# Will this change to a Trainium2 kernel pass its check?

The kernel runs 3 model parts in a row (eva02, sana, gemma270) on the 8 cores of one Trainium2 chip. It is written with Tile and Bass and kept as a source tree under src/, which a build step joins into one file. The check builds it, runs it in the instruction-level simulator with the race detector on, and compares the outputs with a reference. The source before the change passes.

## The change

~~~diff
--- a/src/common/consts.py
+++ b/src/common/consts.py
@@ -16,9 +16,10 @@
         self.ident, self.rot, self.ones = (self.half[:, i, :] for i in range(3))
         self.first = arena.place("first_rows", [128, 128], BF16, "consts", 6528)
         self.eps = {1e-6: self.small[:, 0:1], 1e-5: self.small[:, 1:2]}
-        self.landed = tc.alloc_semaphore("tables")
-    def load(self, queue):
-        queue.dma_start(out=self.full[:], in_=self.nc.inline_tensor(tables(), name="tables")[:, :, :]).then_inc(self.landed, 16)
+        self.landed = [tc.alloc_semaphore(f"tables{i}") for i in range(2)]
+        self.tables = self.nc.inline_tensor(tables(), name="tables")
+    def load(self, queue, i):
+        queue.dma_start(out=self.full[:, i], in_=self.tables[:, i, :]).then_inc(self.landed[i], 16)
     def start(self, s):
         nc = self.nc
         for v, ap in self.eps.items():
@@ -29,9 +30,8 @@
         for p in (0, 64):
             s.dve.sig(nc.vector.memset(self.first[p:p + 1, :], 1.0))
         s.uses(self.first)
-    def cast(self, s):
-        nc = self.nc
-        s.dve.wait_dma(self.landed, 16)
+    def cast(self, s, i):
+        s.dve.wait_dma(self.landed[i], 16)
         s.uses(self.full, self.half, self.small)
-        return s.dve.sig(nc.vector.tensor_copy(self.half[:, 0:2, :], self.full[:]))
+        return s.dve.sig(self.nc.vector.tensor_copy(self.half[:, i], self.full[:, i]))
 
--- a/src/common/env.py
+++ b/src/common/env.py
@@ -4,20 +4,19 @@
 from src.common.rowbias import RowBias
 from src.common.stream import Stream
 from src.common.vectors import Vectors
-NORMS = ("e_a", "e_a2", "e_m", "e_h", "e_p", "s_a", "s_m")
+NORMS = ("e_a0", "e_a1", "e_a2", "e_a3", "e_m", "e_h", "e_p", "s_a", "s_m")
 class Env:
     def __init__(self, tc, arena, ins):
         self.tc, self.arena, self.ins, self.nc = tc, arena, ins, tc.nc
         self.lanes, self.stream, self.consts = Lanes(tc), Stream(tc, arena), Consts(tc, arena)
         e, s, g = (lambda n: ins["eva02_" + n]), (lambda n: ins["sana_" + n]), (lambda n: ins["gemma270_" + n])
-        self.vec_n = Vectors(tc, arena, "vec_n", 3392, [("e_" + n, e(n)) for n in ("g_a", "b_a", "b_q", "b_k", "b_v")])
         self.vec_a = Vectors(tc, arena, "vec_a", 1856, [("e_" + n, e(n)) for n in ("g_m", "b_m", "g_hid", "b_hid")]
                              + [("g_" + n, g(n)) for n in ("g_a", "g_a2", "g_m", "g_m2", "g_qn", "g_kn")] + [("g_" + n, g(n)[0, :]) for n in ("cos", "sin")])
         self.vec_b = Vectors(tc, arena, "vec_b", 2624, [("s_" + n, s(n)) for n in ("g_a", "b_a", "g_m", "b_m", "b_q", "b_mup")], overlap=True)
         self.rows = RowBias(tc, arena, "rows", "rows", 0, 2176, [
             ("e_b_gate", 0, 0, e("b_gate")), ("e_b_up", 32, 0, e("b_up")), ("e_b_o", 64, 0, e("b_o")), ("s_b_o", 64, 1024, s("b_o")), ("e_b_down", 96, 0, e("b_down"))])
         self.normed, self.kv, self.spread = None, None, {}
-        self.sems, self.norms = {}, {n: scratch(arena, n, 4160 + 256 * i) for i, n in enumerate(NORMS)}
+        self.sems, self.norms = {}, {n: scratch(arena, n, 3392 + 256 * i) for i, n in enumerate(NORMS)}
     def sem(self, name):
         if name not in self.sems:
             self.sems[name] = self.tc.alloc_semaphore(name)
--- a/src/eva02/attention.py
+++ b/src/eva02/attention.py
@@ -1,5 +1,5 @@
 from src.eva02.mixing import Mixing
-from src.eva02.own_norm import biases, gains
+from src.eva02.own_norm import biases
 from src.eva02.pairs import Pairs
 from src.eva02.project import K, Q, V, Projections
 from src.eva02.scores import Maxima
@@ -7,47 +7,53 @@
 BEHIND = {1: [(4, 1)], 2: [(5, 0)], 3: [(5, 1), (6, 0)], 4: [(6, 1)], 5: [(7, 0)], 6: [(7, 1)]}
 SCORES = {1: (0, 1), 9: (9, 10), 10: (), 11: (11, 12), 12: (), 13: (13, 14), 14: (), 16: ()}
 PRODUCTS = {9: (8, 9), 10: (), 11: (10, 11), 12: (), 13: (12, 13), 14: (), 15: (14, 15), 16: ()}
-def projections(env, s, t, pr, mx):
-    pr.by_tokens((K, 0))
-    a, b = tables(env, s, t)
+def projections(env, s, t, pr, mx, added):
+    every = range(4)
+    for j in range(2):
+        for i in (K, Q):
+            pr.tokens((i, 0), j)
+    a, b = tables(env, s, t, [(s.dve, added)])
+    for j in range(2, 4):
+        for i in (K, Q):
+            pr.tokens((i, 0), j)
+    pr.read[6], pr.read[7] = b[0:1], b[1:2]
     pr.scale((K, 0), a)
-    pr.finish((Q, 0))
-    pr.read[1], pr.read[3] = b[0:1], b[1:2]
+    pr.scale((Q, 0))
+    pr.tokens((V, 0), 0, 1)
     pr.turn((K, 0))
-    pr.scale((Q, 0))
-    pr.matmuls((K, 1), range(4))
+    pr.tokens((V, 0), 2, 3)
     pr.turn((Q, 0))
-    pr.finish((K, 1), range(4, 8))
-    env.stream.lift("start", s, s.pe, pr.last)
-    mx.pairs.read = {0: pr.read[1], 2: a}
+    mx.pairs.read = {2: a, 0: pr.read[0] + pr.read[1]}
     for u in ((K, 0), (Q, 0)):
         s.pe.wait(*pr.turned[u])
     mx.unit(0, 0, 2)
+    pr.tokens((K, 1), *every)
+    mx.unit(1, 0, 0)
     pr.scale((K, 1), b)
-    pr.matmuls((V, 0), range(4))
-    mx.unit(1, 0, 0)
-    pr.finish((V, 0), range(4, 8))
+    pr.tokens((Q, 1), *every)
+    env.stream.lift("start", s, s.pe, pr.last)
+    mx.unit(2, 0, 2)
     pr.turn((K, 1))
-    mx.unit(2, 0, 2)
-    pr.matmuls((Q, 1), range(4))
     mx.unit(3, 0, 0)
-    pr.finish((Q, 1), range(4, 8))
     s.pe.wait(*pr.turned[K, 1])
     mx.unit(0, 1, 2)
     pr.scale((Q, 1))
-    pr.matmuls((V, 1), range(4))
+    pr.tokens((V, 1), 0, 1)
     mx.unit(1, 1, 0)
     pr.turn((Q, 1))
     mx.unit(2, 1, 2)
     pr.values(0, 6)
+    pr.tokens((V, 1), 2)
     mx.unit(3, 1, 0)
-    pr.finish((V, 1), range(4, 8))
+    pr.tokens((V, 1), 3)
+    mx.pairs.read[1] = pr.read[2]
     mx.pairs.read[3] = pr.read[6] + pr.read[7]
 def run(env, s, t):
     pairs = Pairs(s)
-    pr = Projections(env, s, t, gains(env, s, t, biases(env, s, t)))
+    added, gained = biases(env, s, t)
+    pr = Projections(env, s, t, gained)
     mx, mix = Maxima(env, s, t, pairs), Mixing(env, s, t, pairs)
-    projections(env, s, t, pr, mx)
+    projections(env, s, t, pr, mx, added)
     mx.prepare(0)
     mix.dots(0, 2)
     ahead = pairs.free(3)
@@ -84,6 +90,6 @@
     s.hold(s.act, s.act.n, t["recip"])
     s.reads(env.consts.half, env.consts.first)
     lanes += [(s.pe, end), (s.act, s.act.n - 1)]
-    names = ("expand", "a0", "a1", "a2", "a3", "b0", "b1", "b2", "b3", "w_gain", "bias", "bias16", "raw", "trig", "turn", "qk", "val", "probs", "m_row", "max_part", "max_neg")
+    names = ("expand", "a0", "a1", "a2", "a3", "b0", "b1", "b2", "b3", "w_gain", "gain", "bias", "bias16", "b_qkv", "raw", "trig", "turn", "qk", "val", "probs", "m_row", "max_part", "max_neg")
     s.hold_all(lanes, *(t[n] for n in names))
 
--- a/src/eva02/loads.py
+++ b/src/eva02/loads.py
@@ -1,8 +1,8 @@
 from src.common.stream import Load, by_rows
 from src.eva02.config import CHUNK, chunk
 def loads(g):
-    qkv = [part for i, n in enumerate(("w_q", "w_k", "w_v")) for part in by_rows(g(n), 0, 8, lambda v, i=i: v[:, i], step=8)]
-    out = [Load((3, 8, 128), qkv)]
+    by_runs = lambda n: g(n)[:, :].rearrange("(p k) c -> p k c", k=8)
+    out = [Load((2, 8, 128), [(lambda v, i=i: v[:, i], by_runs(n)) for i, n in enumerate(("w_q", "w_k"))]), Load((8, 128), [(lambda v: v, by_runs("w_v"))])]
     for a, b in ((0, 3), (3, 6), (6, 8)):
         out.append(Load((b - a, 1024), by_rows(g("w_o"), a, b)))
     for j in range(3):
--- a/src/eva02/own_norm.py
+++ b/src/eva02/own_norm.py
@@ -1,19 +1,32 @@
 import concourse.bass as bass
 from src.common.linear import accumulate
 from src.common.norm import RowNorm
-from src.common.ops import ADD, MULT
+from src.common.ops import ADD, FN, MULT
 from src.common.warm import spin
 from src.eva02.config import EPS, half
 from src.eva02.tables import expand
 def loads(env, s, t, g):
     nc, c = env.nc, env.consts
-    x = lambda q, i: q.dma_start(out=t["x4"][:, i], in_=g("x")[i * 128:i * 128 + 128, :]).then_inc(env.sem(f"x{i}"), 16)
-    for i in range(4):
-        x((nc.sync, nc.scalar)[i % 2], i)
-    c.load(nc.scalar)
+    def x(queue, i):
+        h = half((nc.sync, nc.scalar).index(queue))
+        queue.dma_start(out=t["x4"][:, i, h], in_=g("x")[i * 128:i * 128 + 128, h]).then_inc(env.sem(f"x{i}"), 16)
+    small = lambda dst, src, name: nc.sync.dma_start(out=dst, in_=src).then_inc(env.sem(name), 16)
+    for i in range(2):
+        x(nc.sync, i)
+        x(nc.scalar, i)
+    c.load(nc.scalar, 0)
+    for i in (2, 3):
+        x(nc.scalar, i)
     nc.scalar.preload_act_table_set("abs_reciprocal_sqrt_and_small")
-    env.vec_n.load(s, nc.scalar, False)
+    x(nc.sync, 2)
+    small(t["gain16"][:], g("g_a")[:].rearrange("(p k) -> p k", k=8), "gain")
+    small(t["bias16"][:], g("b_a")[:].rearrange("(p k) -> p k", k=8), "biases")
     env.stream.pump(s, 1)
+    x(nc.sync, 3)
+    env.stream.pump(s, 2)
+    for i, n in enumerate("qkv"):
+        small(t["b_qkv"][:, i:i + 1], g(f"b_{n}")[:].unsqueeze(1), "biases")
+    c.load(nc.sync, 1)
     pid = nc.sync.partition_id()
     for i, n in enumerate(("cos", "sin")):
         for part in range(2):
@@ -24,71 +37,115 @@
     env.vec_a.load(s, nc.sync, True)
     env.rows.load(nc.sync)
     env.vec_b.load(s, nc.sync, False)
+class ActNorm:
+    def __init__(self, env, s, site, eps, x, junk):
+        self.nc, self.s, self.m, self.eps, self.x, self.junk = env.nc, s, env.norms[site], env.consts.eps[eps], x, junk
+        self.width = x.shape[-1]
+        s.uses(*self.m.values())
+    def mean(self):
+        mv = self.m["mv"]
+        a = self.s.act.sig(self.nc.scalar.activation(out=self.junk, in_=self.x, func=FN.Identity, accum_out=mv[:, 0:1]))
+        self.s.act.wait(self.s.act, a)
+        self.minus = self.s.act.sig(self.nc.scalar.mul(mv[:, 1:2], mv[:, 0:1], -1.0 / self.width))
+    def finish(self):
+        nc, s, m = self.nc, self.s, self.m
+        s.act.wait(s.act, self.minus)
+        a = s.act.sig(nc.scalar.activation(out=self.junk, in_=self.x, func=FN.Square, bias=m["mv"][:, 1:2], scale=1.0, accum_out=m["st"][:, 0:1]))
+        s.act.wait(s.act, a)
+        self.ready = s.act.sig(nc.scalar.activation(out=m["rs"][:], in_=m["st"][:, 0:1], func=FN.Abs_reciprocal_sqrt, bias=self.eps, scale=1.0 / self.width))
+    def apply(self, out, src):
+        s, m = self.s, self.m
+        s.dve.wait(s.act, self.ready)
+        return s.dve, s.dve.sig(self.nc.vector.tensor_scalar(out=out, in0=src, scalar1=m["mv"][:, 1:2], scalar2=m["rs"][:, 0:1], op0=ADD, op1=MULT))
 def run(env, s, t, g):
-    nc, ar, c = env.nc, env.arena, env.consts
+    nc, ar, c, x = env.nc, env.arena, env.consts, t["x4"]
+    zero = s.pool.sig(nc.gpsimd.memset(t["m_row"][:], 0.0))
+    s.hold(s.pool, s.pool.sig(nc.gpsimd.memset(t["parts"][:], 0.0)), t["parts"])
     loads(env, s, t, g)
     c.start(s)
-    norms, xh_read = {}, {}
-    def statistics(i):
-        norms[i] = RowNorm(env, s, ("e_a", "e_a2")[i % 2], EPS)
-        s.dve.wait_dma(env.sem(f"x{i}"), 16)
-        for h in range(2):
-            norms[i].chunk(t["x4"][:, i, half(h)])
-        norms[i].finish()
+    expand(env, s, t)
+    s.pe.wait(s.dve, s.dve.n)
+    spin(nc, s, ar, 6, c.ones, t["m_row"][:, 0:512], 9, [(s.pool, zero)])
+    norms = {i: RowNorm(env, s, f"e_a{i}", EPS) for i in (0, 2, 3)}
+    norms[1] = ActNorm(env, s, "e_a1", EPS, x[:, 1], t["junk"][:])
+    pe_read, act_read = {}, {}
+    def chunk(i, *hs):
+        s.dve.wait_dma(env.sem(f"x{i}"), 32)
+        for h in hs:
+            norms[i].chunk(x[:, i, half(h)])
     def turn(i):
         xh = t["xh"][:, i % 2]
         if i > 1:
-            s.dve.wait(s.pe, xh_read[i - 2])
-        s.pe.wait(*norms[i].apply(xh, t["x4"][:, i]))
+            s.dve.wait(s.pe, pe_read[i - 2])
+        s.pe.wait(*norms[i].apply(xh, x[:, i]))
+        tiles = xh.rearrange("t (p k) -> t k p", k=8)
         for k in range(8):
-            v = nc.tensor.transpose(ar.bank16(i)[:, k * 128:k * 128 + 128], xh[:, k * 128:k * 128 + 128], c.ident)
-        xh_read[i] = s.pe.sig(v)
-        s.act.wait(s.pe, xh_read[i])
-        a = s.act.sig(nc.scalar.copy(t[f"a{i}"][:].rearrange("p k c -> p (k c)"), ar.bank16(i)))
-        s.hold(s.act, a, t[f"a{i}"], *([ar.pairs[i // 2]] if i % 2 else []))
-    s.pool.sig(nc.gpsimd.memset(t["m_row"][:], 0.0))
-    s.hold(s.pool, s.pool.sig(nc.gpsimd.memset(t["parts"][:], 0.0)), t["parts"])
-    expand(env, s, t)
-    statistics(0)
-    statistics(1)
-    ready = c.cast(s)
-    s.pe.wait(s.dve, ready)
-    warm = lambda n: spin(nc, s, ar, 6, c.ident, c.half[:].rearrange("p a b -> p (a b)"), n, [])
+            if i == 3 and k == 4:
+                done = s.pe.sig(v)
+                s.pe.wait(s.act, act_read[2])
+            bank = ar.bank16(i - (i == 3 and k > 3))
+            v = nc.tensor.transpose(bank[:, k * 128:k * 128 + 128], tiles[:, k], c.ident)
+        pe_read[i] = s.pe.sig(v)
+        return done if i == 3 else None
+    def evacuate(i):
+        s.act.wait(s.pe, pe_read[i])
+        act_read[i] = s.act.sig(nc.scalar.copy(t[f"a{i}"][:].rearrange("p k c -> p (k c)"), ar.bank16(i)))
+        s.hold(s.act, act_read[i], t[f"a{i}"], *([ar.pairs[0]] if i == 1 else []))
+    s.act.wait_dma(env.sem("x1"), 32)
+    norms[1].mean()
+    chunk(0, 0, 1)
+    norms[0].finish()
+    norms[1].finish()
+    s.pe.wait(s.dve, c.cast(s, 0))
+    chunk(2, 0)
     turn(0)
-    warm(4)
-    statistics(2)
+    chunk(2, 1)
+    norms[2].finish()
+    evacuate(0)
     turn(1)
-    env.vec_n.transpose(s, c.ident, ready, 7, lane=s.act)
-    warm(4)
-    statistics(3)
+    gained = gains(env, s, t)
+    chunk(3, 0)
     turn(2)
-    warm(2)
-    turn(3)
-    s.hold(s.act, env.vec_n.ready, ar.pairs[3])
+    evacuate(1)
+    chunk(3, 1)
+    norms[3].finish()
+    evacuate(2)
+    first = turn(3)
+    flat = t["a3"][:].rearrange("p k c -> p (k c)")
+    s.act.wait(s.pe, first)
+    a = s.act.sig(nc.scalar.copy(flat[:, 0:512], ar.bank16(3)[:, 0:512]))
+    s.dve.wait(s.pe, pe_read[3])
+    d = s.dve.sig(nc.vector.tensor_copy(flat[:, 512:1024], ar.bank16(2)[:, 512:1024]))
+    s.hold_all([(s.act, a), (s.dve, d)], t["a3"], ar.pairs[1])
+    c.cast(s, 1)
+    s.hold(s.pe, s.pe.n, ar.pairs[3])
     nc.scalar.preload_act_table_set("natural_log_exp_and_others")
-    s.uses(t["m_row"], t["x4"], t["xh"], t["x_own"], env.rows.tile, t["angles"])
+    s.uses(t["m_row"], x, t["xh"], t["junk"], t["x_own"], env.rows.tile, t["angles"], t["bias16"], t["gain16"], t["b_qkv"])
+    return gained
+def gains(env, s, t):
+    nc, w = env.nc, env.stream.peek(0)
+    s.dve.wait_dma(env.sem("gain"), 16)
+    s.dve.wait(s.dve, s.dve.sig(nc.vector.tensor_copy(t["gain"][:], t["gain16"][:])))
+    s.dve.wait_dma(*env.stream.landed(0))
+    for k in range(8):
+        n = s.dve.sig(nc.vector.tensor_scalar(out=t["w_gain"][:, 0:2, k, :], in0=w[:, :, k, :], scalar1=t["gain"][:, k:k + 1], scalar2=None, op0=MULT))
+    s.hold(s.dve, n, t["w_gain"], t["gain"], env.stream.slot(0))
 def biases(env, s, t):
-    nc, ar, v, w = env.nc, env.arena, env.vec_n, env.stream.peek(0)
-    b16 = s.dve.sig(nc.vector.tensor_copy(t["bias16"][:], v.cols[:, 8:16]))
-    load, _ = env.stream.take(s)
-    s.pe.wait(s.dve, b16)
+    nc, ar, (kq, v) = env.nc, env.arena, [env.stream.take(s) for _ in range(2)]
+    s.pe.wait_dma(env.sem("biases"), 16 * 4)
     for i in range(3):
-        x = accumulate(nc, s, ar.bank(6)[:, i:i + 1], [(w[:, i, k, :], t["bias16"][:, k:k + 1]) for k in range(8)])
+        w = kq[1][:, i] if i < 2 else v[1]
+        x = accumulate(nc, s, ar.bank(6)[:, i:i + 1], [(w[:, k, :], t["bias16"][:, k:k + 1]) for k in range(8)])
     p = s.pe.sig(x)
-    def add():
-        s.dve.wait(s.pe, p)
-        s.act.wait(s.dve, s.dve.sig(nc.vector.tensor_tensor(out=t["bias"][:], in0=ar.bank(6)[:, 0:3], in1=v.cols[:, 16:19], op=ADD)))
-    return load, p, add
-def gains(env, s, t, bias):
-    nc, v, w, (load, p, add) = env.nc, env.vec_n, env.stream.peek(0), bias
-    s.dve.wait_dma(*env.stream.landed(0))
-    counts = []
+    s.dve.wait(s.pe, p)
+    s.dve.wait_dma(env.sem("biases"), 16 * 4)
+    added = s.dve.sig(nc.vector.tensor_tensor(out=t["bias"][:], in0=ar.bank(6)[:, 0:3], in1=t["b_qkv"][:], op=ADD))
+    s.act.wait(s.dve, added)
+    s.dve.wait_dma(*env.stream.landed(1))
     for k in range(8):
-        counts.append(s.dve.sig(nc.vector.tensor_scalar(out=t["w_gain"][:, :, k, :], in0=w[:, :, k, :], scalar1=v.cols[:, k:k + 1], scalar2=None, op0=MULT)))
-        if k == 4:
-            add()
-    env.stream.give(s, load, p)
-    s.hold(s.dve, counts[-1], env.stream.slot(load))
-    s.reads(v.cols)
-    return counts
+        n = s.dve.sig(nc.vector.tensor_scalar(out=t["w_gain"][:, 2, k, :], in0=v[1][:, k, :], scalar1=t["gain"][:, k:k + 1], scalar2=None, op0=MULT))
+    for load, _ in (kq, v):
+        env.stream.give(s, load, p)
+    s.hold(s.dve, n, env.stream.slot(v[0]))
+    return added, n
 
--- a/src/eva02/plan.py
+++ b/src/eva02/plan.py
@@ -6,6 +6,7 @@
     "raw": ([128, 3, 1024], BF16, "work", 9216),
     "x4": ([128, 4, 1024], BF16, "work", 15360),
     "xh": ([128, 2, 1024], BF16, "work", 9216),
+    "junk": ([128, 1024], BF16, "work", 13312),
     "w_gain": ([128, 3, 8, 128], BF16, "work", 23552),
     "turn": ([128, 2, 2, 512], BF16, "work", 15360),
     "probs": ([128, 6, 2, 512], BF16, "work", 23552),
@@ -14,6 +15,9 @@
     "xh_m": ([128, 1024], BF16, "work", 37888),
     "bias": ([128, 3], F32, "work", 44032),
     "bias16": ([128, 8], BF16, "work", 44064),
+    "gain16": ([128, 8], BF16, "work", 44096),
+    "gain": ([128, 8], F32, "work", 44128),
+    "b_qkv": ([128, 3], BF16, "work", 44160),
     "x2": ([128, 1024], F32, "work", 0),
     "h2T": ([128, 8, 128], BF16, "land", 17664),
     "gate_b": ([128, 448], F32, "work", 4096),
--- a/src/eva02/project.py
+++ b/src/eva02/project.py
@@ -1,7 +1,7 @@
 from src.common.ops import FN, MULT
 from src.eva02.config import half
 Q, K, V = 0, 1, 2
-BANK = {(K, 0): 0, (K, 1): 1, (Q, 0): 2, (V, 0): 3, (Q, 1): 2, (V, 1): 3}
+BANK = {(K, 0): 0, (Q, 0): 1, (V, 0): 2, (K, 1): 3, (Q, 1): 2, (V, 1): 3}
 TURN = {(K, 0): 6, (Q, 0): 7, (K, 1): 6, (Q, 1): 7}
 class Projections:
     def __init__(self, env, s, t, gained):
@@ -9,25 +9,18 @@
         self.nc, self.ar, self.c = env.nc, env.arena, env.consts
         self.raw, self.scaled, self.rotated, self.turned, self.read = {}, {}, {}, {}, {}
         self.w = t["w_gain"]
-    def _matmul(self, u, k, j, start, stop):
-        out = self.ar.bank(BANK[u])[:, j * 128:j * 128 + 128]
-        return self.nc.tensor.matmul(out, self.w[:, u[0], k, :], self.t[f"{'ab'[u[1]]}{j}"][:, k, :], start=start, stop=stop)
-    def matmuls(self, u, ks):
-        if ks[0] == 0:
-            for w in self.read.get(BANK[u], ()):
-                self.s.pe.wait(*w)
-        for k in ks:
-            for j in range(4):
-                v = self._matmul(u, k, j, k == 0 and j == 0, k == 7 and j == 3)
-        return v
-    def finish(self, u, ks=range(8)):
-        self._raw(u, self.matmuls(u, ks))
-    def by_tokens(self, u):
-        for j in range(4):
+    def tokens(self, u, *js):
+        s, (i, ch) = self.s, u
+        if i == V:
+            s.pe.wait(s.dve, self.gained)
+        for j in js:
+            for w in self.read.get(BANK[u], ()) if j == 0 else ():
+                s.pe.wait(*w)
+            out = self.ar.bank(BANK[u])[:, j * 128:j * 128 + 128]
             for k in range(8):
-                self.s.pe.wait(self.s.dve, self.gained[k])
-                v = self._matmul(u, k, j, j == 0 and k == 0, j == 3 and k == 7)
-        self._raw(u, v)
+                v = self.nc.tensor.matmul(out, self.w[:, i, k, :], self.t[f"{'ab'[ch]}{j}"][:, k, :], start=j == 0 and k == 0, stop=j == 3 and k == 7)
+        if j == 3:
+            self._raw(u, v)
     def _raw(self, u, last):
         nc, s, (i, ch) = self.nc, self.s, u
         self.last = s.pe.sig(last)
--- a/src/eva02/tables.py
+++ b/src/eva02/tables.py
@@ -6,13 +6,15 @@
         out = t["expand"][:, i].rearrange("p t (j two) -> p t j two", two=2)
         env.expanded.append(s.pool.sig(nc.gpsimd.tensor_copy(out, t["angles"][:, i].unsqueeze(3).to_broadcast([128, 8, 32, 2]))))
     s.hold(s.pool, env.expanded[1], t["expand"])
-BANKS = ((4, 5), (1, 3))
-def tables(env, s, t):
+BANKS = ((4, 5), (6, 7))
+def tables(env, s, t, free):
     nc, ar, c, out = env.nc, env.arena, env.consts, []
     for ch in range(2):
         got = []
         for i, lane in enumerate((s.dve, s.act)):
             ps = ar.bank16(BANKS[ch][i])[:, 0:512]
+            for w in free if ch else ():
+                s.pe.wait(*w)
             for k in range(4):
                 for h in range(2):
                     v = nc.tensor.transpose(ps[h * 64:h * 64 + 64, k * 128:k * 128 + 128], t["expand"][:, i, 4 * ch + k, :], c.ident)
--- a/src/schedule.py
+++ b/src/schedule.py
@@ -17,10 +17,10 @@
     eva, sana, st, gemma = eva02_loads.loads(e), sana_loads.loads(s), env.stream, gemma_loads.weights(g)
     keys = [gemma_loads.keys(g, i) for i in range(4)]
     for loads, fence in (
-        (eva[:1], "start"),
-        (eva[1:10] + keys[0] + eva[10:11], "mix"),
-        (eva[11:13], "h_mlp"),
-        (eva[13:] + keys[1] + sana[:3], "stats"),
+        (eva[:2], "start"),
+        (eva[2:11] + keys[0] + eva[11:12], "mix"),
+        (eva[12:14], "h_mlp"),
+        (eva[14:] + keys[1] + sana[:3], "stats"),
         (sana[3:4], "part"),
         (sana[4:6] + keys[2], "h_s"),
         (sana[6:9], "states"),
~~~

## Review

The diff moves the input norm, the stream loads and several tiles in src/. The question is which files src/ holds, so that the owners of memory, semaphores and stream slots can be opened.

~~~text
$ wc -l src/*
     1 src/NAME
   206 src/build.py
    26 src/common/arena.py
    36 src/common/consts.py
    24 src/common/env.py
    47 src/common/exchange.py
    52 src/common/lanes.py
     9 src/common/linear.py
    29 src/common/norm.py
     6 src/common/ops.py
    15 src/common/outputs.py
    23 src/common/rowbias.py
    77 src/common/stream.py
    31 src/common/turn.py
    38 src/common/vectors.py
     7 src/common/warm.py
    88 src/eva02/attention.py
    12 src/eva02/config.py
    72 src/eva02/gate.py
    97 src/eva02/hidden.py
    23 src/eva02/layer.py
    14 src/eva02/loads.py
    59 src/eva02/mixing.py
    52 src/eva02/mlp_in.py
    93 src/eva02/own_norm.py
    12 src/eva02/pairs.py
    42 src/eva02/plan.py
    69 src/eva02/project.py
    41 src/eva02/scores.py
    23 src/eva02/tables.py
    70 src/gemma270/attend.py
    37 src/gemma270/cache.py
     6 src/gemma270/config.py
    30 src/gemma270/hand.py
    39 src/gemma270/layer.py
    32 src/gemma270/leave.py
    12 src/gemma270/loads.py
    75 src/gemma270/mlp.py
    26 src/gemma270/plan.py
    76 src/gemma270/project.py
    10 src/gemma270/rms.py
    17 src/main.py
    79 src/sana/attend.py
    14 src/sana/config.py
   113 src/sana/enter.py
    88 src/sana/layer.py
    15 src/sana/loads.py
    87 src/sana/mlp.py
    22 src/sana/plan.py
    62 src/schedule.py
  2234 total
~~~

The listing shows src/common/stream.py at 77 lines. The question is how Stream places loads in slots, which queue and semaphore each load uses, and what pump, peek, take, give and landed wait for.

~~~text
$ cat -n src/common/stream.py | sed -n '1,77p'
1	from src.common.arena import BF16, SLOTS, SLOT
2	class Load:
3	    def __init__(self, shape, parts):
4	        self.shape, self.parts = shape, parts
5	class Stream:
6	    def __init__(self, tc, arena):
7	        self.nc, self.arena = tc.nc, arena
8	        self.filled = [tc.alloc_semaphore(f"filled{i}") for i in range(SLOTS)]
9	        self.level = [0] * SLOTS
10	        self.slots = [arena.place(f"slot{i}", [128, SLOT // 2], BF16, "ring", i * SLOT) for i in range(SLOTS)]
11	        self.fences, self.extras = {}, {}
12	        self.loads, self.issued, self.taken, self.credit, self.target = [], 0, 0, {}, {}
13	    def add(self, loads):
14	        self.loads += loads
15	    def fence(self, name):
16	        self.fences[name] = len(self.loads)
17	    def then(self, name, load):
18	        self.extras[name] = load
19	    def lift(self, name, s, lane, count):
20	        del self.fences[name]
21	        self.pump(s, after=(lane, count))
22	        if name in self.extras:
23	            self.extras[name](s)
24	    def slot(self, n):
25	        return self.slots[n % SLOTS]
26	    def view(self, n):
27	        shape = self.loads[n].shape
28	        size = 1
29	        for d in shape:
30	            size *= d
31	        flat = self.slot(n)[:, 0:size]
32	        if len(shape) == 1:
33	            return flat
34	        names = " ".join("abc"[:len(shape)])
35	        return flat.rearrange(f"p ({names}) -> p {names}", **dict(zip("abc", shape)))
36	    def pump(self, s, upto=None, after=None):
37	        if after:
38	            self.nc.sync.wait_ge(after[0].sem, after[1])
39	        while self.issued < min([upto or len(self.loads), len(self.loads), *self.fences.values()]):
40	            n = self.issued
41	            if n >= SLOTS:
42	                if n - SLOTS not in self.credit:
43	                    return
44	                lane, count = self.credit[n - SLOTS]
45	                if lane is not None:
46	                    self.nc.sync.wait_ge(lane.sem, count)
47	            view = self.view(n)
48	            for pick, src in self.loads[n].parts:
49	                self.nc.sync.dma_start(out=pick(view), in_=src).then_inc(self.filled[n % SLOTS], 16)
50	                self.level[n % SLOTS] += 16
51	            self.target[n] = self.level[n % SLOTS]
52	            s.hold(s.pe, max(s.pe.n, 1), self.slot(n))
53	            self.issued += 1
54	    def peek(self, n):
55	        return self.view(n)
56	    def landed(self, n):
57	        return self.filled[n % SLOTS], self.target[n]
58	    def take(self, s):
59	        n = self.taken
60	        self.taken += 1
61	        s.pe.wait_dma(self.filled[n % SLOTS], self.target[n])
62	        s.late.append((self.slot(n), lambda: n in self.credit))
63	        return n, self.view(n)
64	    def give(self, s, n, count):
65	        self.credit[n] = (s.pe, count)
66	        s.hold(s.pe, count, self.slot(n))
67	        self.pump(s)
68	    def settle(self):
69	        self.credit = {n: (None, 0) for n in self.credit}
70	def by_rows(src, k0, k1, pick=lambda v: v, cols=None, step=1):
71	    src = src[:, :] if cols is None else src[:, cols]
72	    out = []
73	    for k in range(k0, k1, step):
74	        n = min(step, k1 - k)
75	        part = src[k * 128:(k + n) * 128, :].rearrange("(k p) c -> p k c", k=n)
76	        out.append((lambda v, a=k - k0, b=k - k0 + n: pick(v)[:, a:b], part))
77	    return out
~~~

The listing shows src/common/lanes.py at 52 lines. The question is how sig, wait, wait_dma, hold, hold_all, uses and reads are built and which of them create waits on an engine.

~~~text
$ cat -n src/common/lanes.py | sed -n '1,52p'
1	from contextlib import contextmanager
2	class Lane:
3	    def __init__(self, eng, sem):
4	        self.eng, self.sem, self.n, self.seen = eng, sem, 0, {}
5	    def sig(self, inst):
6	        inst.then_inc(self.sem, 1)
7	        self.n += 1
8	        return self.n
9	    def wait(self, other, n):
10	        if n > self.seen.get(id(other), 0):
11	            self.seen[id(other)] = n
12	            self.eng.wait_ge(other.sem, n)
13	    def wait_dma(self, sem, n):
14	        self.eng.wait_ge(sem, n)
15	class Section:
16	    def __init__(self, nc, sems):
17	        self.pe, self.act, self.dve, self.pool = (
18	            Lane(e, s) for e, s in zip((nc.tensor, nc.scalar, nc.vector, nc.gpsimd), sems)
19	        )
20	        self.done, self.all, self.read, self.late, self.norm_read = {}, [], [], [], {}
21	    def hold(self, lane, n, *tensors):
22	        self.done.setdefault((lane.sem, n), []).extend(t[:] for t in tensors)
23	    def hold_all(self, waits, *tensors):
24	        for w in waits:
25	            self.hold(*w, *tensors)
26	    def uses(self, *tensors):
27	        self.all.extend(tensors)
28	    def reads(self, *tensors):
29	        self.read.extend(tensors)
30	    def close(self):
31	        first = max(self.pe.n - 1, 1)
32	        for tensor, given in self.late:
33	            if not given():
34	                self.hold(self.pe, first, tensor)
35	        self.hold(self.dve, 1, *self.read)
36	        lanes = [x for x in (self.pe, self.act, self.dve, self.pool) if x.n]
37	        for x in lanes:
38	            self.hold(x, x.n, *self.all)
39	        return self.done
40	class Lanes:
41	    def __init__(self, tc):
42	        self.tc = tc
43	        self.sets = [[tc.alloc_semaphore(f"{e}{i}") for e in ("pe", "act", "dve", "pool")] for i in range(2)]
44	        self.turn = 0
45	    @contextmanager
46	    def section(self, name):
47	        s = Section(self.tc.nc, self.sets[self.turn])
48	        self.turn ^= 1
49	        done = {}
50	        with self.tc.tile_critical(name=name, done=done):
51	            yield s
52	            done.update(s.close())
~~~

The listing shows src/eva02/plan.py at 42 lines. The question is which tiles lie in work at 13312 and at 44096 to 44166, where the change places junk, gain16, gain and b_qkv.

~~~text
$ cat -n src/eva02/plan.py | sed -n '1,42p'
1	from src.common.ops import BF16, F32
2	PLAN = {
3	    "trig": ([128, 2, 1024], BF16, "work", 0),
4	    "expand": ([128, 2, 8, 64], BF16, "work", 4096),
5	    "angles": ([128, 2, 8, 32], BF16, "work", 8192),
6	    "raw": ([128, 3, 1024], BF16, "work", 9216),
7	    "x4": ([128, 4, 1024], BF16, "work", 15360),
8	    "xh": ([128, 2, 1024], BF16, "work", 9216),
9	    "w_gain": ([128, 3, 8, 128], BF16, "work", 23552),
10	    "turn": ([128, 2, 2, 512], BF16, "work", 15360),
11	    "probs": ([128, 6, 2, 512], BF16, "work", 23552),
12	    "recip": ([128, 512], F32, "work", 35840),
13	    "x_own": ([128, 1024], BF16, "work", 39936),
14	    "xh_m": ([128, 1024], BF16, "work", 37888),
15	    "bias": ([128, 3], F32, "work", 44032),
16	    "bias16": ([128, 8], BF16, "work", 44064),
17	    "x2": ([128, 1024], F32, "work", 0),
18	    "h2T": ([128, 8, 128], BF16, "land", 17664),
19	    "gate_b": ([128, 448], F32, "work", 4096),
20	    "silu": ([128, 3, 448], BF16, "work", 6144),
21	    "b_kv": ([128, 2, 576], BF16, "work", 30720),
22	    "b_md": ([128, 1152], BF16, "work", 33024),
23	    "up_b": ([128, 448], F32, "work", 27520),
24	    "hid": ([128, 2, 1344], BF16, "work", 8832),
25	    "hidT": ([128, 2, 11, 128], BF16, "work", 14208),
26	    "y": ([128, 1152], BF16, "work", 19840),
27	    "part_out": ([128, 1024], BF16, "work", 37888),
28	    "stat": ([128, 2, 24], F32, "consts", 5952),
29	    "stat_all": ([128, 2, 2, 24], F32, "consts", 6144),
30	    "own": ([128, 8, 128], BF16, "land", 0),
31	    "h2T_par": ([128, 8, 128], BF16, "land", 2048),
32	    "part_in": ([128, 1024], BF16, "land", 4096),
33	    "stat_par": ([128, 2, 24], F32, "land", 6144),
34	    "val": ([128, 8, 128], BF16, "cache", 18432),
35	    "qk": ([128, 2, 1024], BF16, "cache", 20480),
36	    "m_row": ([128, 1024], BF16, "cache", 24576),
37	    "mix": ([128, 8, 128], BF16, "cache", 26624),
38	    "max_part": ([128, 8, 2, 2], F32, "cache", 28672),
39	    "max_neg": ([128, 2, 8], BF16, "cache", 28800),
40	    "b_gu": ([128, 2, 1344], BF16, "cache", 28928),
41	}
42	PLAN |= {f"{h}{i}": ([128, 8, 128], BF16, "cache", 8192 * n + 2048 * i) for n, h in enumerate("ab") for i in range(4)}
~~~

The diff places junk at work 13312 to 15360, inside the listed raw (9216 plus 6144) and clear of x4 at 15360; hazards so far: junk against raw, norm scratch offsets, biases semaphore counts, slot release, banks 6 and 7, PE waits. The question is where env.py puts vectors and norms.

~~~text
$ cat -n src/common/env.py | sed -n '1,24p'
1	from src.common.consts import Consts
2	from src.common.lanes import Lanes
3	from src.common.norm import scratch
4	from src.common.rowbias import RowBias
5	from src.common.stream import Stream
6	from src.common.vectors import Vectors
7	NORMS = ("e_a", "e_a2", "e_m", "e_h", "e_p", "s_a", "s_m")
8	class Env:
9	    def __init__(self, tc, arena, ins):
10	        self.tc, self.arena, self.ins, self.nc = tc, arena, ins, tc.nc
11	        self.lanes, self.stream, self.consts = Lanes(tc), Stream(tc, arena), Consts(tc, arena)
12	        e, s, g = (lambda n: ins["eva02_" + n]), (lambda n: ins["sana_" + n]), (lambda n: ins["gemma270_" + n])
13	        self.vec_n = Vectors(tc, arena, "vec_n", 3392, [("e_" + n, e(n)) for n in ("g_a", "b_a", "b_q", "b_k", "b_v")])
14	        self.vec_a = Vectors(tc, arena, "vec_a", 1856, [("e_" + n, e(n)) for n in ("g_m", "b_m", "g_hid", "b_hid")]
15	                             + [("g_" + n, g(n)) for n in ("g_a", "g_a2", "g_m", "g_m2", "g_qn", "g_kn")] + [("g_" + n, g(n)[0, :]) for n in ("cos", "sin")])
16	        self.vec_b = Vectors(tc, arena, "vec_b", 2624, [("s_" + n, s(n)) for n in ("g_a", "b_a", "g_m", "b_m", "b_q", "b_mup")], overlap=True)
17	        self.rows = RowBias(tc, arena, "rows", "rows", 0, 2176, [
18	            ("e_b_gate", 0, 0, e("b_gate")), ("e_b_up", 32, 0, e("b_up")), ("e_b_o", 64, 0, e("b_o")), ("s_b_o", 64, 1024, s("b_o")), ("e_b_down", 96, 0, e("b_down"))])
19	        self.normed, self.kv, self.spread = None, None, {}
20	        self.sems, self.norms = {}, {n: scratch(arena, n, 4160 + 256 * i) for i, n in enumerate(NORMS)}
21	    def sem(self, name):
22	        if name not in self.sems:
23	            self.sems[name] = self.tc.alloc_semaphore(name)
24	        return self.sems[name]
~~~

The earlier lines did not show how RowNorm uses its scratch. The question is which region and sizes scratch takes, what RowNorm writes to st, mv and rs, and which waits apply returns.

~~~text
$ cat -n src/common/norm.py | sed -n '1,29p'
1	from src.common.ops import F32, FN, MULT, SUB
2	def scratch(arena, name, at):
3	    p = lambda n, w, o: arena.place(f"{name}_{n}", [128, w], F32, "consts", at + o)
4	    return {"st": p("st", 36, 0), "mv": p("mv", 2, 160), "rs": p("rs", 1, 192)}
5	class RowNorm:
6	    def __init__(self, env, s, site, eps):
7	        self.site = site
8	        self.nc, self.s, self.m, self.eps, self.n = env.tc.nc, s, env.norms[site], env.consts.eps[eps], 0
9	        s.uses(*self.m.values())
10	        s.reads(env.consts.small)
11	    def chunk(self, src, *ready):
12	        i, self.n = self.n, self.n + 1
13	        for w in ready:
14	            self.s.dve.wait(*w)
15	        if i == 0 and self.s.norm_read.get(self.site):
16	            self.s.dve.wait(*self.s.norm_read[self.site])
17	        self.last = self.s.dve.sig(self.nc.vector.bn_stats(out=self.m["st"][:, 6 * i:6 * i + 6], in_=src))
18	        return self.last
19	    def finish(self):
20	        nc, s, m = self.nc, self.s, self.m
21	        s.dve.wait(s.dve, self.last)
22	        a = s.dve.sig(nc.vector.bn_aggr(out=m["mv"][:], in_=m["st"][:, 0:6 * self.n]))
23	        s.act.wait(s.dve, a)
24	        self.ready = s.act.sig(nc.scalar.activation(out=m["rs"][:], in_=m["mv"][:, 1:2], func=FN.Abs_reciprocal_sqrt, bias=self.eps, scale=1.0))
25	    def apply(self, out, src):
26	        s, m = self.s, self.m
27	        s.dve.wait(s.act, self.ready)
28	        s.norm_read[self.site] = (s.act, self.ready)
29	        return s.dve, s.dve.sig(self.nc.vector.tensor_scalar(out=out, in0=src, scalar1=m["mv"][:, 0:1], scalar2=m["rs"][:, 0:1], op0=SUB, op1=MULT))
~~~

The diff rewrites projections and the final hold list in attention.py. The question is in what order the old code used banks, reads and turns, and what follows in run with mixing.

~~~text
$ cat -n src/eva02/attention.py | sed -n '1,80p'
1	from src.eva02.mixing import Mixing
2	from src.eva02.own_norm import biases, gains
3	from src.eva02.pairs import Pairs
4	from src.eva02.project import K, Q, V, Projections
5	from src.eva02.scores import Maxima
6	from src.eva02.tables import tables
7	BEHIND = {1: [(4, 1)], 2: [(5, 0)], 3: [(5, 1), (6, 0)], 4: [(6, 1)], 5: [(7, 0)], 6: [(7, 1)]}
8	SCORES = {1: (0, 1), 9: (9, 10), 10: (), 11: (11, 12), 12: (), 13: (13, 14), 14: (), 16: ()}
9	PRODUCTS = {9: (8, 9), 10: (), 11: (10, 11), 12: (), 13: (12, 13), 14: (), 15: (14, 15), 16: ()}
10	def projections(env, s, t, pr, mx):
11	    pr.by_tokens((K, 0))
12	    a, b = tables(env, s, t)
13	    pr.scale((K, 0), a)
14	    pr.finish((Q, 0))
15	    pr.read[1], pr.read[3] = b[0:1], b[1:2]
16	    pr.turn((K, 0))
17	    pr.scale((Q, 0))
18	    pr.matmuls((K, 1), range(4))
19	    pr.turn((Q, 0))
20	    pr.finish((K, 1), range(4, 8))
21	    env.stream.lift("start", s, s.pe, pr.last)
22	    mx.pairs.read = {0: pr.read[1], 2: a}
23	    for u in ((K, 0), (Q, 0)):
24	        s.pe.wait(*pr.turned[u])
25	    mx.unit(0, 0, 2)
26	    pr.scale((K, 1), b)
27	    pr.matmuls((V, 0), range(4))
28	    mx.unit(1, 0, 0)
29	    pr.finish((V, 0), range(4, 8))
30	    pr.turn((K, 1))
31	    mx.unit(2, 0, 2)
32	    pr.matmuls((Q, 1), range(4))
33	    mx.unit(3, 0, 0)
34	    pr.finish((Q, 1), range(4, 8))
35	    s.pe.wait(*pr.turned[K, 1])
36	    mx.unit(0, 1, 2)
37	    pr.scale((Q, 1))
38	    pr.matmuls((V, 1), range(4))
39	    mx.unit(1, 1, 0)
40	    pr.turn((Q, 1))
41	    mx.unit(2, 1, 2)
42	    pr.values(0, 6)
43	    mx.unit(3, 1, 0)
44	    pr.finish((V, 1), range(4, 8))
45	    mx.pairs.read[3] = pr.read[6] + pr.read[7]
46	def run(env, s, t):
47	    pairs = Pairs(s)
48	    pr = Projections(env, s, t, gains(env, s, t, biases(env, s, t)))
49	    mx, mix = Maxima(env, s, t, pairs), Mixing(env, s, t, pairs)
50	    projections(env, s, t, pr, mx)
51	    mx.prepare(0)
52	    mix.dots(0, 2)
53	    ahead = pairs.free(3)
54	    s.pe.wait(*pr.turned[Q, 1])
55	    p = mx.scores(4, 0, ahead)
56	    pr.values(1, 3)
57	    rows = mx.rows(0, 1)
58	    pairs.read[1] = rows + pr.read[3]
59	    mix.dots(1, 0)
60	    mx.reduce(4, 0, ahead, p)
61	    pairs.rotate((1, 0, 3))
62	    for n in range(1, 17):
63	        if n in (1, 8):
64	            if n == 8:
65	                mix.dots(n)
66	            for w in rows:
67	                s.pe.wait(*w)
68	        for m in SCORES.get(n, (n,)):
69	            mix.scores(m)
70	        for i, half in BEHIND.get(n, ()):
71	            pair = pairs.take()
72	            mx.reduce(i, half, pair, mx.scores(i, half, pair))
73	        if n == 7:
74	            mx.prepare(1)
75	            rows, lanes = mx.rows(1, 3), [(s.dve, s.dve.n)]
76	            pairs.rotate((0, 1) if mix.at[7] == 1 else (1, 0))
77	        for m in PRODUCTS.get(n, (n - 1,)):
78	            end = mix.products(m, 2 + m // 8)
79	        if n == 8:
80	            mix.divide(0, 2, end, on_act=False)
~~~

The diff replaces matmuls, finish and by_tokens with tokens in project.py. The question is what _raw, scale, turn and values write, which bank each reads, and which entries of read and turned they set.

~~~text
$ cat -n src/eva02/project.py | sed -n '1,69p'
1	from src.common.ops import FN, MULT
2	from src.eva02.config import half
3	Q, K, V = 0, 1, 2
4	BANK = {(K, 0): 0, (K, 1): 1, (Q, 0): 2, (V, 0): 3, (Q, 1): 2, (V, 1): 3}
5	TURN = {(K, 0): 6, (Q, 0): 7, (K, 1): 6, (Q, 1): 7}
6	class Projections:
7	    def __init__(self, env, s, t, gained):
8	        self.env, self.s, self.t, self.gained = env, s, t, gained
9	        self.nc, self.ar, self.c = env.nc, env.arena, env.consts
10	        self.raw, self.scaled, self.rotated, self.turned, self.read = {}, {}, {}, {}, {}
11	        self.w = t["w_gain"]
12	    def _matmul(self, u, k, j, start, stop):
13	        out = self.ar.bank(BANK[u])[:, j * 128:j * 128 + 128]
14	        return self.nc.tensor.matmul(out, self.w[:, u[0], k, :], self.t[f"{'ab'[u[1]]}{j}"][:, k, :], start=start, stop=stop)
15	    def matmuls(self, u, ks):
16	        if ks[0] == 0:
17	            for w in self.read.get(BANK[u], ()):
18	                self.s.pe.wait(*w)
19	        for k in ks:
20	            for j in range(4):
21	                v = self._matmul(u, k, j, k == 0 and j == 0, k == 7 and j == 3)
22	        return v
23	    def finish(self, u, ks=range(8)):
24	        self._raw(u, self.matmuls(u, ks))
25	    def by_tokens(self, u):
26	        for j in range(4):
27	            for k in range(8):
28	                self.s.pe.wait(self.s.dve, self.gained[k])
29	                v = self._matmul(u, k, j, j == 0 and k == 0, j == 3 and k == 7)
30	        self._raw(u, v)
31	    def _raw(self, u, last):
32	        nc, s, (i, ch) = self.nc, self.s, u
33	        self.last = s.pe.sig(last)
34	        s.act.wait(s.pe, self.last)
35	        out = self.t["raw"][:, i, half(ch)]
36	        self.raw[u] = s.act.sig(nc.scalar.activation(out=out, in_=self.ar.bank(BANK[u]), func=FN.Identity, bias=self.t["bias"][:, i:i + 1], scale=1.0))
37	        self.read[BANK[u]] = [(s.act, self.raw[u])]
38	    def scale(self, u, ready=()):
39	        nc, s, t, (i, ch), b = self.nc, self.s, self.t, u, len(self.scaled) % 2
40	        for x in ready:
41	            s.dve.wait(*x)
42	        s.dve.wait(s.act, self.raw[u])
43	        if b in self.rotated:
44	            s.dve.wait(s.pe, self.rotated[b])
45	        raw = t["raw"][:, i, half(ch)].unsqueeze(1).to_broadcast([128, 2, 512])
46	        self.scaled[u] = b, s.dve.sig(nc.vector.tensor_tensor(out=t["turn"][:, b], in0=raw, in1=t["trig"][:, :, half(ch)], op=MULT))
47	    def turn(self, u):
48	        nc, s, (i, ch), bank, (b, ready) = self.nc, self.s, u, TURN[u], self.scaled[u]
49	        for w in self.read.get(bank, ()):
50	            s.pe.wait(*w)
51	        s.pe.wait(s.dve, ready)
52	        for j, m in enumerate((self.c.ident, self.c.rot)):
53	            v = nc.tensor.matmul(self.ar.bank(bank), m, self.t["turn"][:, b, j], start=j == 0, stop=j == 1)
54	        self.rotated[b] = s.pe.sig(v)
55	        s.act.wait(s.pe, self.rotated[b])
56	        self.turned[u] = (s.act, s.act.sig(nc.scalar.copy(self.t["qk"][:, i, half(ch)], self.ar.bank(bank))))
57	        self.read[bank] = [self.turned[u]]
58	    def values(self, ch, bank):
59	        nc, s, t = self.nc, self.s, self.t
60	        s.pe.wait(s.act, self.raw[V, ch])
61	        for w in self.read.get(bank, ()):
62	            s.pe.wait(*w)
63	        for j in range(4):
64	            col = ch * 512 + j * 128
65	            v = nc.tensor.transpose(self.ar.bank16(bank)[:, j * 128:j * 128 + 128], t["raw"][:, V, col:col + 128], self.c.ident)
66	        p = s.pe.sig(v)
67	        s.act.wait(s.pe, p)
68	        out = t["val"][:, ch * 4:ch * 4 + 4].rearrange("p a b -> p (a b)")
69	        self.read[bank] = [(s.act, s.act.sig(nc.scalar.copy(out, self.ar.bank16(bank)[:, 0:512])))]
~~~

The diff sets mx.pairs.read for pairs 0 to 3. The question is which banks and pairs Maxima.unit writes.

~~~text
$ cat -n src/eva02/scores.py | sed -n '1,41p'
1	from src.common.ops import MAX, MIN, X
2	from src.eva02.config import half as columns
3	ROWS = [slice(0, 64), slice(64, 128)]
4	class Maxima:
5	    def __init__(self, env, s, t, pairs):
6	        self.s, self.t, self.nc, self.ar, self.c, self.pairs = s, t, env.nc, env.arena, env.consts, pairs
7	    def scores(self, i, half, pair):
8	        qk, banks = self.t["qk"], self.ar.pairs[pair]
9	        for h in range(2):
10	            r = ROWS[h]
11	            v = self.nc.tensor.matmul(banks[:, columns(h)], qk[r, 0, i * 128:i * 128 + 128], qk[r, 1, columns(half)], start=True, stop=True)
12	        return self.s.pe.sig(v)
13	    def reduce(self, i, half, pair, p):
14	        s = self.s
15	        s.dve.wait(s.pe, p)
16	        n = s.dve.sig(self.nc.vector.tensor_reduce(out=self.t["max_part"][:, i, half], in_=self.ar.pairs[pair][:].rearrange("p (h c) -> p h c", h=2), axis=X, op=MAX, negate=True))
17	        self.pairs.read[pair] = [(s.dve, n)]
18	    def unit(self, i, half, pair):
19	        self.reduce(i, half, pair, self.scores(i, half, self.pairs.free(pair)))
20	    def prepare(self, ch):
21	        nc, s, t = self.nc, self.s, self.t
22	        i4 = slice(ch * 4, ch * 4 + 4)
23	        s.dve.wait(s.dve, s.dve.n)
24	        out = t["max_neg"][:, :, i4].rearrange("p h i -> p i h")
25	        self.ready = s.dve.sig(nc.vector.tensor_tensor(out=out, in0=t["max_part"][:, i4, 0], in1=t["max_part"][:, i4, 1], op=MIN))
26	    def rows(self, ch, pair):
27	        nc, s, t = self.nc, self.s, self.t
28	        self.pairs.free(pair)
29	        s.pe.wait(s.dve, self.ready)
30	        ps = self.ar.bank(2 * pair)
31	        for h in range(2):
32	            for j in range(4):
33	                v = nc.tensor.matmul(ps[h * 64:h * 64 + 1, j * 128:j * 128 + 128], t["max_neg"][:, h, ch * 4 + j:ch * 4 + j + 1], self.c.ident, start=True, stop=True)
34	        p = s.pe.sig(v)
35	        c5 = columns(ch)
36	        s.dve.wait(s.pe, p)
37	        s.act.wait(s.pe, p)
38	        n = s.dve.sig(nc.vector.tensor_copy(t["m_row"][0:1, c5], ps[0:1, :]))
39	        a = s.act.sig(nc.scalar.copy(t["m_row"][64:65, c5], ps[64:65, :]))
40	        self.pairs.read[pair] = [(s.dve, n), (s.act, a)]
41	        return self.pairs.read[pair]
~~~

The earlier lines did not show the class Pairs. The question is how pairs.read is consumed and what free returns, since the changed projections fill read in another order.

~~~text
$ cat -n src/eva02/pairs.py | sed -n '1,12p'
1	class Pairs:
2	    def __init__(self, s):
3	        self.s, self.read, self.order, self.n = s, {}, (), 0
4	    def free(self, pair):
5	        for w in self.read.get(pair, ()):
6	            self.s.pe.wait(*w)
7	        return pair
8	    def rotate(self, order):
9	        self.order, self.n = order, 0
10	    def take(self):
11	        self.n += 1
12	        return self.free(self.order[(self.n - 1) % len(self.order)])
~~~

The earlier lines did not show the section boundaries. The question is how own_norm.run and attention.run are called in src/eva02/layer.py, in one or two sections, and whether the return value is used.

~~~text
$ cat -n src/eva02/layer.py | sed -n '1,23p'
1	from src.eva02 import attention, gate, hidden, mlp_in, own_norm
2	def run(env, t, ex):
3	    section, g = env.lanes.section, lambda n: env.ins["eva02_" + n]
4	    with section("e_norm") as s:
5	        own_norm.run(env, s, t, g)
6	    ex.to_partner(*((f"h{i}", t[f"b{i}"][:], t[f"a{i}"][:]) for i in range(4)))
7	    with section("e_attention") as s:
8	        attention.run(env, s, t)
9	    ex.swap("mix", t["own"][:], t["mix"][:])
10	    env.stream.settle()
11	    with section("e_out") as s:
12	        loads = mlp_in.run(env, s, t)
13	    ex.to_partner(("h_mlp", t["h2T_par"][:], t["h2T"][:]))
14	    env.stream.settle()
15	    with section("e_gate") as s:
16	        gate.rest(env, s, t, loads)
17	    ex.to_partner(("stats", t["stat_par"][:], t["stat"][:]))
18	    env.stream.settle()
19	    with section("e_down") as s:
20	        loads = hidden.down_partner(env, s, t)
21	    ex.to_partner(("part", t["part_in"][:], t["part_out"][:]))
22	    env.stream.settle()
23	    return loads
~~~

layer.py shows own_norm and attention in two sections. The question is whether vec_a and vec_b reach past 3392 and what they wait for.

~~~text
$ cat -n src/common/vectors.py | sed -n '1,38p'
1	from src.common.ops import BF16, F32
2	class Vectors:
3	    def __init__(self, tc, arena, name, at, entries, overlap=False):
4	        self.nc, self.arena, self.entries, self.overlap, self.col, n = tc.nc, arena, entries, overlap, {}, 0
5	        for key, vec in entries:
6	            self.col[key] = n
7	            n += -(-vec.shape[0] // 128)
8	        self.n = n
9	        self.rows = arena.place(name + "_rows", [128, 128], BF16, "consts", at + 512)
10	        self.cols = arena.place(name + "_cols", [128, 128], F32, "consts", at)
11	        self.landed, self.total = tc.alloc_semaphore(name), 0
12	    def load(self, s, queue, clear):
13	        if clear:
14	            queue.wait_ge(s.dve.sem, s.dve.sig(self.nc.vector.memset(self.rows[:], 0.0)))
15	        s.uses(self.rows)
16	        for key, vec in self.entries:
17	            at, full = self.col[key], vec.shape[0] // 128
18	            if full:
19	                queue.dma_start(out=self.rows[at:at + full, :], in_=vec[0:full * 128].rearrange("(k p) -> k p", p=128)).then_inc(self.landed, 16)
20	                self.total += 16
21	            if vec.shape[0] % 128 and self.overlap:
22	                queue.dma_start(out=self.rows[at + full:at + full + 1, :], in_=vec[vec.shape[0] - 128:].unsqueeze(0)).then_inc(self.landed, 16)
23	                self.total += 16
24	            elif vec.shape[0] % 128:
25	                queue.dma_start(out=self.rows[at + full:at + full + 1, 0:vec.shape[0] % 128], in_=vec[full * 128:].unsqueeze(0)).then_inc(self.landed, 16)
26	                self.total += 16
27	    def transpose(self, s, ident, ready, bank, lane=None):
28	        lane = lane or s.dve
29	        s.pe.wait_dma(self.landed, self.total)
30	        s.pe.wait(s.dve, ready)
31	        ps = self.arena.bank16(bank)[:, 0:self.n]
32	        n = s.pe.sig(self.nc.tensor.transpose(ps, self.rows[0:self.n, :], ident[0:self.n, 0:self.n]))
33	        lane.wait(s.pe, n)
34	        self.ready = lane.sig(self.nc.scalar.copy(self.cols[:, 0:self.n], ps) if lane is s.act else self.nc.vector.tensor_copy(self.cols[:, 0:self.n], ps))
35	        s.hold(lane, self.ready, self.rows, self.cols)
36	        return self.ready
37	    def __call__(self, key, k=0):
38	        return self.cols[:, self.col[key] + k:self.col[key] + k + 1]
~~~

vec_a at 1856 and vec_b at 2624 each take 512 plus 256 bytes, so vec_b ends at 3392 where the changed scratch starts. The accumulator's overwrite rule, the one-element DMA columns of b_qkv, the rest of attention.py after line 80, and mixing.py were not settled by any line read. The question now is whether the check passes.

## Verdict

1. The change replaces vec_n with gain16, bias16 and b_qkv, splits load 0 in two, moves the K and Q gains into e_norm, computes the statistics of token tile 1 on the scalar engine, and reassigns banks.
2. Memory: vec_b ends at 2624+768=3392 (vectors.py 9-10); nine scratches end at 3392+9*256=5696, below stat at 5952. junk (13312 to 15360) aliases raw; e_norm lists it under uses, so attention's writes wait for e_norm's final counts (lanes.py 36-38).
3. Counts: each x semaphore gets 2*16 and is waited at 32; biases gets 4*16 and is waited at 64.
4. Slots: slot 1's credit counts PE's bias matmuls, while DVE still reads w_v. The start fence holds later loads until PE passes (Q,1), after (V,0) has waited for the gains.
5. w_gain: e_norm holds K and Q at DVE's count; PE also waits there for a later DVE apply. V waits for gained.
6. Banks: tables wait for added before banks 6 and 7; Q1 and V1 wait through read, while K1, the first use of bank 3 in attention, finds no entry there; pair 0 waits for both raws; rows frees pair 1 on read[2], and line 58 adds read[3].
7. ActNorm waits between its steps. Row order 8p+k matches weights, gain and bias.
8. Weightiest risk, slot reuse, comes out ordered. Still open: accum_out's overwrite, two-byte DMA columns, the attention tail and mixing.py; failure there is judged less likely.

Forecast: passes.

## The check

~~~text
tile_stack_eva02_sana_gemma270.py: 48 modules, 2138 lines
Relative error of output 0 in the simulator: 4.937e-03
Relative error of output 1 in the simulator: 4.374e-03
Relative error of output 2 in the simulator: 5.852e-03
1 passed
~~~

## What the pass rests on

The check answered that the changed kernel passes, with relative errors of at most 5.852e-03. Bank 6 carries the bias sums until DVE reads them, and the tables now write there. The question is whether the changed src/eva02/tables.py holds another wait ahead of that write besides the loop over free.

~~~text
$ cat -n src/eva02/tables.py | sed -n '1,26p'
1	from src.eva02.config import half
2	def expand(env, s, t):
3	    nc, env.expanded = env.nc, []
4	    for i in range(2):
5	        s.pool.wait_dma(env.sem(f"angles{i}"), 32)
6	        out = t["expand"][:, i].rearrange("p t (j two) -> p t j two", two=2)
7	        env.expanded.append(s.pool.sig(nc.gpsimd.tensor_copy(out, t["angles"][:, i].unsqueeze(3).to_broadcast([128, 8, 32, 2]))))
8	    s.hold(s.pool, env.expanded[1], t["expand"])
9	BANKS = ((4, 5), (6, 7))
10	def tables(env, s, t, free):
11	    nc, ar, c, out = env.nc, env.arena, env.consts, []
12	    for ch in range(2):
13	        got = []
14	        for i, lane in enumerate((s.dve, s.act)):
15	            ps = ar.bank16(BANKS[ch][i])[:, 0:512]
16	            for w in free if ch else ():
17	                s.pe.wait(*w)
18	            for k in range(4):
19	                for h in range(2):
20	                    v = nc.tensor.transpose(ps[h * 64:h * 64 + 64, k * 128:k * 128 + 128], t["expand"][:, i, 4 * ch + k, :], c.ident)
21	            lane.wait(s.pe, s.pe.sig(v))
22	            dst = t["trig"][:, i, half(ch)]
23	            got.append((lane, lane.sig(nc.scalar.copy(dst, ps) if lane is s.act else nc.vector.tensor_copy(dst, ps))))
24	        out.append(got)
25	    return out
~~~

The changed own_norm.py sets the order of the bias matmuls, the DVE sum and the V gains. The question is whether PE in biases waits for any DVE count after its bias matmuls, which could order bank 6 without free.

~~~text
$ cat -n src/eva02/own_norm.py | sed -n '122,155p'
122	    nc.scalar.preload_act_table_set("natural_log_exp_and_others")
123	    s.uses(t["m_row"], x, t["xh"], t["junk"], t["x_own"], env.rows.tile, t["angles"], t["bias16"], t["gain16"], t["b_qkv"])
124	    return gained
125	def gains(env, s, t):
126	    nc, w = env.nc, env.stream.peek(0)
127	    s.dve.wait_dma(env.sem("gain"), 16)
128	    s.dve.wait(s.dve, s.dve.sig(nc.vector.tensor_copy(t["gain"][:], t["gain16"][:])))
129	    s.dve.wait_dma(*env.stream.landed(0))
130	    for k in range(8):
131	        n = s.dve.sig(nc.vector.tensor_scalar(out=t["w_gain"][:, 0:2, k, :], in0=w[:, :, k, :], scalar1=t["gain"][:, k:k + 1], scalar2=None, op0=MULT))
132	    s.hold(s.dve, n, t["w_gain"], t["gain"], env.stream.slot(0))
133	def biases(env, s, t):
134	    nc, ar, (kq, v) = env.nc, env.arena, [env.stream.take(s) for _ in range(2)]
135	    s.pe.wait_dma(env.sem("biases"), 16 * 4)
136	    for i in range(3):
137	        w = kq[1][:, i] if i < 2 else v[1]
138	        x = accumulate(nc, s, ar.bank(6)[:, i:i + 1], [(w[:, k, :], t["bias16"][:, k:k + 1]) for k in range(8)])
139	    p = s.pe.sig(x)
140	    s.dve.wait(s.pe, p)
141	    s.dve.wait_dma(env.sem("biases"), 16 * 4)
142	    added = s.dve.sig(nc.vector.tensor_tensor(out=t["bias"][:], in0=ar.bank(6)[:, 0:3], in1=t["b_qkv"][:], op=ADD))
143	    s.act.wait(s.dve, added)
144	    s.dve.wait_dma(*env.stream.landed(1))
145	    for k in range(8):
146	        n = s.dve.sig(nc.vector.tensor_scalar(out=t["w_gain"][:, 2, k, :], in0=v[1][:, k, :], scalar1=t["gain"][:, k:k + 1], scalar2=None, op0=MULT))
147	    for load, _ in (kq, v):
148	        env.stream.give(s, load, p)
149	    s.hold(s.dve, n, env.stream.slot(v[0]))
150	    return added, n
~~~

Lines 16 and 17 of tables.py hold the one PE wait on added in that function, and biases in own_norm.py gives PE no wait on DVE after line 139. The question is whether the run reports a race in bank 6 when those two lines are gone.

The wait on free in tables.py lines 16 and 17 makes PE hold the second half's transposes into banks 6 and 7 until DVE has passed added, the sum that reads the bias columns of bank 6 at own_norm.py line 142. The change newly puts those transposes there. Without the wait, the K and Q token matmuls ahead of the tables and the first tables carry no DVE wait in the lines read, so the transposes into bank 6 overwrite the three bias columns with no order against DVE's read. The race detector should report a RaceCondition on pair3.

~~~diff
--- a/src/eva02/tables.py
+++ b/src/eva02/tables.py
@@ -13,8 +13,6 @@
         got = []
         for i, lane in enumerate((s.dve, s.act)):
             ps = ar.bank16(BANKS[ch][i])[:, 0:512]
-            for w in free if ch else ():
-                s.pe.wait(*w)
             for k in range(4):
                 for h in range(2):
                     v = nc.tensor.transpose(ps[h * 64:h * 64 + 64, k * 128:k * 128 + 128], t["expand"][:, i, 4 * ch + k, :], c.ident)
~~~

Data race: the build should succeed and the simulator should stop with a RaceCondition between the tensor engine's transpose into bank 6 of pair3 and the vector engine's read of the bias sums in biases.

~~~text
tile_stack_eva02_sana_gemma270.py: 48 modules, 2136 lines
E   concourse.bass_interp.WorkerRaceCondition: Worker process crashed during simulation: 1 (exit code 1), 2 (exit code 1), 3 (exit code 1), 4 (exit code 1), 5 (exit code 1), 6 (exit code 1), 7 (exit code 1), 8 (exit code 1)
E   Worker 1 raised bass_rust.PsumBankConflict: PSUM bank conflict (core 0): PE WRITE(pair3) and the earlier DVE READ(pair3) both use PSUM bank 6, partitions 0-31, and nothing orders them: the earlier instruction is DVE instruction #33 and engine PE is only synchronized with DVE instructions through #32. Two engines may not access one 2048-byte PSUM bank within the same 32-partition quadrant at the same time, reads included and whether or not their bytes overlap (here partitions 0-127 on DVE and 0-63 on PE): the bank is one single-ported RAM per partition and the hardware does not arbitrate. On trn2 the NEFF runs to completion and NRT reports TRAINIUM_NC_ERROR_TYPE_PSUM_COLLISION (NRT_EXEC_COMPLETED_WITH_ERR, code 1004), a colliding read can return corrupted data and a colliding Activation or DVE write is mostly dropped; measured for every pairing of a PE write, an Activation read or write and a DVE read or write in one block, clean across quadrants and across banks. Order the two with a semaphore wait, or put them on different banks. (neuron-cc's scheduler fences such pairs, in a pa
E   Prior Instruction I-3052 : DVE TensorTensor wait:S[pe0]>=6 out=[dt.float32@timed_kernel/bias_157_set:[[3, 128], [1, 3]]] in=[dt.float32@pair3_set:[[1024, 128], [1, 3]], dt.bfloat16@timed_kernel/b_qkv_161_set:[[3, 128], [1, 3]]] op=AluOpType.add  update:S[dve1]++1 layer=timed_kernel
E   Current Instruction I-3117 :  PE Matmult out=[dt.bfloat16@pair3_set:[[2048, 64], [1, 128]]] in=[dt.bfloat16@timed_kernel/tables_b_109_set:[[384, 128], [1, 128]], dt.bfloat16@timed_kernel/expand_145_set+256:[[1024, 128], [1, 64]]] start_tensor_calc=True stop_tensor_calc=True is_transpose=True tile_size=(128, 64) tile_position=(0, 0)  layer=timed_kernel
E   Prior READ AP: PhysicalAccessPattern(ap=[[1024, 128], [1, 3]], offset=0, dtype=dt.float32, dynamic_ap_info=None, memref='pair3', memsetref='pair3_set', shape_register=None, bass_ap=None)
E   Current WRITE AP: PhysicalAccessPattern(ap=[[2048, 64], [1, 128]], offset=0, dtype=dt.bfloat16, dynamic_ap_info=None, memref='pair3', memsetref='pair3_set', shape_register=None, bass_ap=None)
E   Prior Instruction Traceback:
E     File "test_sim_stack_eva02_sana_gemma270.py", line 1161, in test_tile_stack_eva02_sana_gemma270
E       _rtest()
E     File "test_sim_stack_eva02_sana_gemma270.py", line 867, in test_tile_stack_eva02_sana_gemma270
E       _ret = tile_stack_eva02_sana_gemma270_kernel(tc, ins, outs)
E     File "src/main.py:17, in tile_stack_eva02_sana_gemma270_kernel
E       schedule__run(common_env__Env(tc, common_arena__Arena(tc.nc, ctx), ins), outs)
E     File "src/schedule.py:47, in schedule__run
E       sana_layer__enter_section(env, t, ex, eva02_layer__run(env, t, ex))
E     File "src/eva02/layer.py:8, in eva02_layer__run
E       eva02_attention__run(env, s, t)
E     File "src/eva02/attention.py:53, in eva02_attention__run
E       added, gained = eva02_own_norm__biases(env, s, t)
E     File "src/eva02/own_norm.py:142, in eva02_own_norm__biases
E       added = s.dve.sig(nc.vector.tensor_tensor(out=t["bias"][:], in0=ar.bank(6)[:, 0:3], in1=t["b_qkv"][:], op=common_ops__ADD))
E   Current Instruction Traceback:
E     File "test_sim_stack_eva02_sana_gemma270.py", line 1161, in test_tile_stack_eva02_sana_gemma270
E       _rtest()
E     File "test_sim_stack_eva02_sana_gemma270.py", line 867, in test_tile_stack_eva02_sana_gemma270
E       _ret = tile_stack_eva02_sana_gemma270_kernel(tc, ins, outs)
E     File "src/main.py:17, in tile_stack_eva02_sana_gemma270_kernel
E       schedule__run(common_env__Env(tc, common_arena__Arena(tc.nc, ctx), ins), outs)
E     File "src/schedule.py:47, in schedule__run
E       sana_layer__enter_section(env, t, ex, eva02_layer__run(env, t, ex))
E     File "src/eva02/layer.py:8, in eva02_layer__run
E       eva02_attention__run(env, s, t)
E     File "src/eva02/attention.py:56, in eva02_attention__run
E       eva02_attention__projections(env, s, t, pr, mx, added)
E     File "src/eva02/attention.py:15, in eva02_attention__projections
E       a, b = eva02_tables__tables(env, s, t, [(s.dve, added)])
E     File "src/eva02/tables.py:18, in eva02_tables__tables
E       v = nc.tensor.transpose(ps[h * 64:h * 64 + 64, k * 128:k * 128 + 128], t["expand"][:, i, 4 * ch + k, :], c.ident)
E   (The other workers' errors are in this exception's `raised`, and on stderr.)
1 failed
~~~

## Why

The changed kernel passes, and one part of the reason is isolated. In src/eva02/tables.py the second half's transposes now go to banks 6 and 7, while `biases` in own_norm.py still leaves the bias sums in bank 6 for DVE to read at line 142. The loop over `free` makes PE wait for `added`, the count signalled by that DVE sum. Removing the loop alone failed with PsumBankConflict: a PE transpose into bank 6 of pair3 was unordered against DVE instruction #33, the sum, with PE synchronized only through #32. The runs do not isolate stream slot reuse, the aliasing of `junk` and `raw`, or the new statistics.

In these runs, bank 6 held where PE's next write to it after the bias matmuls came behind a wait for a DVE count at or past the bias sum, and failed without that wait.

Read before the verdict: src/common/stream.py:1-77, src/common/lanes.py:1-52, src/eva02/plan.py:1-42, src/common/env.py:1-24, src/common/norm.py:1-29, src/eva02/attention.py:1-80, src/eva02/project.py:1-69, src/eva02/scores.py:1-41, src/eva02/pairs.py:1-12, src/eva02/layer.py:1-23, src/common/vectors.py:1-38.
